# Will this change to a Trainium2 kernel pass its check?

The kernel runs 3 model parts in a row (persimmon, moonl, qwen317) on the 8 cores of one Trainium2 chip. It is written with Tile and Bass and kept as a source tree under src/, which a build step joins into one file. The check builds it, runs it in the instruction-level simulator with the race detector on, and compares the outputs with a reference. The source before the change passes.

## The change

~~~diff
--- a/src/persimmon/attention.py
+++ b/src/persimmon/attention.py
@@ -2,7 +2,7 @@
 from src.persimmon.config import HEAD, HEADS
 class View:
     prefix, heads, chunks, chunks_a_step = "p_", HEADS, 4, 1
-    fillers = dict.fromkeys(range(1, 6), 2)
+    fillers = dict.fromkeys(range(0, 6), 1)
     def __init__(self, job):
         self.job, self.mem = job, job.mem
         self.operands = [job.mem.qkT], [job.mem.v], [job.mem.wo]
--- a/src/persimmon/opening.py
+++ b/src/persimmon/opening.py
@@ -20,7 +20,7 @@
         self.flip_banks, job.v_marks, job.qkT_marks = m.ring(6, 7), [None] * 6, [None] * 6
         self.rotation, self.sets, self.full, self.normed, self.flipped = Rotation(job), {}, {}, {}, {}
     def banks(self, t):
-        return self.mem.banks[t % 3], self.mem.banks[3 + t % 3]
+        return (self.mem.banks[7], self.mem.banks[6]) if t == 5 else (self.mem.banks[t % 3], self.mem.banks[3 + t % 3])
     def norm(self, t):
         self.normed[t] = norm_in.norm_tile(self.job, t)
     def turn_over(self, tiles, every):
@@ -58,31 +58,32 @@
             self.one(2, which)
         self.norm(3)
         self.begin(1)
+        self.turn_over((3,), 2)
+        self.all(3)
         stats = norm_in.stats_on_act(job, 4)
         self.norm(5)
         self.finish(0)
-        self.turn_over((3,), 2)
-        self.all(3)
         self.begin(2)
+        self.normed[4] = norm_in.apply_stats(job, 4, *stats)
         self.finish(1)
-        self.normed[4] = norm_in.apply_stats(job, 4, *stats)
         self.turn_over((4, 5), 4)
         self.flip(0)
         self.all(4)
         self.begin(3)
         self.finish(2)
         self.flip(1)
+        tables.vectors(job, self.vectors)
+    def last(self):
         self.all(5)
         self.begin(4)
         self.finish(3)
-        self.flip(2)
-        tables.vectors(job, self.vectors)
+        self.flip(2, self.mem.banks[4])
         self.finish(4)
-        self.flip(3)
+        self.flip(3, self.mem.banks[5])
         self.begin(5)
-        self.flip(4)
         return self.full[5]
     def close(self, bank):
+        self.flip(4, bank)
         self.finish(5)
         self.flip(5, bank)
         tables.columns(self.job, bank)
--- a/src/schedule.py
+++ b/src/schedule.py
@@ -1,6 +1,5 @@
 from src.common.arena import BF16
 from src.common.attend import advance, finish
-from src.common.warm import keep
 from src.moonl import attention as m_attention
 from src.moonl import config as m_config
 from src.moonl import enter as m_enter
@@ -28,19 +27,18 @@
 def persimmon_opening(job):
     m = job.mem
     opening = p_opening.Opening(job, p_plan.VECTORS + m_plan.VECTORS + q_plan.VECTORS)
-    projected = opening.projections()
+    opening.projections()
+    steps = p_attention.begin(job).tiles(range(6), sender(job))
+    advance(steps, 2)
+    projected = opening.last()
     m_plan.load_projections(job, [projected])
-    steps = p_attention.begin(job).tiles(range(6), sender(job))
     advance(steps, 3)
-    keep(job, m.banks[7], 4)
     opening.close(m.banks[7])
     return opening.own, steps
-def persimmon_attention_up(job):
+def persimmon_attention_up(job, own, steps):
     m, x = job.mem, job.exchange
     received = numbered(m, "recv", range(6))
-    with job.section():
-        own, steps = persimmon_opening(job)
-    with x.block([*(r[:] for r in received), m.gathered0[:], m.gathered1[:]], sends=8):
+    if True:
         for t in range(6):
             if t == 4:
                 with job.section():
@@ -68,7 +66,6 @@
             raised = up.blocks(1, range(8))
             m_plan.load_gate_up(job, [raised])
             m_plan.load_attention(job, [raised])
-            m_attention.silence_copy(job)
     job.up_ready = up.ready
 def own_rows(job, half):
     return getattr(job.mem, f"rows{half}")[: m_config.rows(half), : m_config.WIDTH]
@@ -82,13 +79,14 @@
     gathers = [m.tokens0, m.tokens1, m.latent0, m.latent1]
     job.tail_marks, job.normed2_read, job.latn_read = [None, None], None, None
     flips = (m.banks[4], m.banks[5])
-    with x.block([*(r[:] for r in received), *(g[:] for g in gathers)], sends=10):
+    if True:
         banks = m.ring(0, 1, 2, 3)
         for t in range(6):
             rows = sender(job)(t)
             with job.section():
                 if t == 3:
                     m_project.widen_angles(job)
+                    m_attention.silence_copy(job)
                 if t == 4:
                     normed = enter_moonl(job, 0)
                 copies, lowered = p_mlp.down(job, t, rows, banks, (job.up_ready, *job.wdn_marks))
@@ -137,9 +135,8 @@
     m, x = job.mem, job.exchange
     received = numbered(m, "recv", range(5))
     narrow = lambda t: t[:, : m_config.WIDTH]
-    y0 = [job.nc.dram_tensor(f"y0_rows{half}", [8, 48, 2048], BF16) for half in range(2)]
-    buffers = [*(r[:] for r in received), m.tokens0[:], m.tokens1[:], *(y[:, :, :] for y in y0)]
-    with x.block(buffers, sends=9):
+    y0 = job.y0
+    if True:
         for t in range(5):
             with job.section():
                 _, rows, copies = finish(steps)
@@ -180,9 +177,8 @@
     m, x = job.mem, job.exchange
     received = numbered(m, "recv", range(6))
     narrow = lambda t: t[:, : m_config.WIDTH]
-    y1 = [job.nc.dram_tensor(f"y1_rows{half}", [8, m_config.rows(half), m_config.WIDTH], BF16) for half in range(2)]
-    buffers = [*(r[:] for r in received[:5]), narrow(received[5]), *(y[:, :, :] for y in y1)]
-    with x.block(buffers, sends=8):
+    y1 = job.y1
+    if True:
         banks = m.ring(0, 1, 2, 3)
         for t in (3, 4, 0, 1, 2):
             rows = sender(job)(t)
@@ -203,7 +199,7 @@
 def qwen317(job):
     m, x = job.mem, job.exchange
     banks, flip_bank = m.ring(0, 1, 2, 3), m.banks[4]
-    with x.block([m.recv0[:]], sends=1):
+    if True:
         job.act.preload_act_table_set("natural_log_exp_and_others")
         with job.section():
             read = q_enter.tokens(job, m.recv5, banks, flip_bank)
@@ -214,15 +210,23 @@
             softened = q_attend.soften(job, m.banks[6], scored)
             mixed = q_attend.values(job, m.banks[7], flip_bank, softened)
             q_finish.product(job, mixed, banks, m.y3)
-        x.stack_rows(m.recv0[:], m.y3[:])
-        with job.section():
-            q_finish.total(job, m.recv0, banks)
+        x.stack_rows(m.recv4[:], m.y3[:])
+        with job.section():
+            q_finish.total(job, m.recv4, banks)
 def run(job):
     p_plan.place(job.mem)
     m_plan.place(job.mem)
     q_plan.place(job.mem)
+    m = job.mem
+    job.y0 = [job.nc.dram_tensor(f"y0_rows{half}", [8, 48, 2048], BF16) for half in range(2)]
+    job.y1 = [job.nc.dram_tensor(f"y1_rows{half}", [8, m_config.rows(half), m_config.WIDTH], BF16) for half in range(2)]
+    gathers = [m.gathered0, m.gathered1, m.tokens0, m.tokens1, m.latent0, m.latent1]
+    buffers = [*(t[:] for t in numbered(m, "recv", range(6)) + gathers), *(y[:, :, :] for y in job.y0 + job.y1)]
     with job.tc.manual_schedule():
-        persimmon_attention_up(job)
+      with job.section():
+        own, steps = persimmon_opening(job)
+      with job.exchange.block(buffers, sends=36):
+        persimmon_attention_up(job, own, steps)
         gate_up, y0 = moonl_attention(job, *persimmon_down_moonl_entry(job))
         y1 = moonl_down(job, gate_up)
         with job.tc.If(job.rank < 1):
~~~

## Review

The diff merges five x.block regions into one job.exchange.block with sends=36, while the old blocks declared 8, 10, 9, 8 and 1. From the top of src/schedule.py: which sections and sends stood around the old persimmon block, and where do gathered0 and recv tiles enter?

~~~text
$ cat -n src/schedule.py | sed -n '1,80p'
1	from src.common.arena import BF16
2	from src.common.attend import advance, finish
3	from src.common.warm import keep
4	from src.moonl import attention as m_attention
5	from src.moonl import config as m_config
6	from src.moonl import enter as m_enter
7	from src.moonl import middle as m_middle
8	from src.moonl import mlp as m_mlp
9	from src.moonl import plan as m_plan
10	from src.moonl import project as m_project
11	from src.moonl import tail as m_tail
12	from src.persimmon import attention as p_attention
13	from src.persimmon import middle as p_middle
14	from src.persimmon import mlp as p_mlp
15	from src.persimmon import opening as p_opening
16	from src.persimmon import plan as p_plan
17	from src.persimmon import tail as p_tail
18	from src.qwen317 import attend as q_attend
19	from src.qwen317 import enter as q_enter
20	from src.qwen317 import finish as q_finish
21	from src.qwen317 import plan as q_plan
22	from src.qwen317 import prepare as q_prepare
23	from src.qwen317 import project as q_project
24	def numbered(m, name, numbers):
25	    return [getattr(m, f"{name}{i}") for i in numbers]
26	def sender(job):
27	    return lambda tile: getattr(job.mem, f"send{tile % 3}")
28	def persimmon_opening(job):
29	    m = job.mem
30	    opening = p_opening.Opening(job, p_plan.VECTORS + m_plan.VECTORS + q_plan.VECTORS)
31	    projected = opening.projections()
32	    m_plan.load_projections(job, [projected])
33	    steps = p_attention.begin(job).tiles(range(6), sender(job))
34	    advance(steps, 3)
35	    keep(job, m.banks[7], 4)
36	    opening.close(m.banks[7])
37	    return opening.own, steps
38	def persimmon_attention_up(job):
39	    m, x = job.mem, job.exchange
40	    received = numbered(m, "recv", range(6))
41	    with job.section():
42	        own, steps = persimmon_opening(job)
43	    with x.block([*(r[:] for r in received), m.gathered0[:], m.gathered1[:]], sends=8):
44	        for t in range(6):
45	            if t == 4:
46	                with job.section():
47	                    advance(steps, 1)
48	                    p_middle.flip_half(job, 0, normed, (m.banks[0], m.banks[1]))
49	                x.gather(m.gathered0[:], m.flipped0[:])
50	            with job.section():
51	                if t == 3:
52	                    advance(steps, 3)
53	                    normed = p_middle.norm_rows(job, 0, own[0], m.ring(0, 1, 7))
54	                _, rows, copies = finish(steps)
55	                job.result([rows], copies)
56	            x.scatter(received[t][:], rows[:])
57	        assert next(steps, None) is None
58	        up = p_mlp.Up(job)
59	        with job.section():
60	            up.blocks(0, range(0, 1))
61	            normed = p_middle.norm_rows(job, 1, own[1], m.ring(6, 7))
62	            up.blocks(0, range(1, 4))
63	            p_middle.flip_half(job, 1, normed, (m.banks[4], m.banks[5]))
64	        x.gather(m.gathered1[:], m.flipped1[:])
65	        with job.section():
66	            up.blocks(0, range(4, 8))
67	        with job.section():
68	            raised = up.blocks(1, range(8))
69	            m_plan.load_gate_up(job, [raised])
70	            m_plan.load_attention(job, [raised])
71	            m_attention.silence_copy(job)
72	    job.up_ready = up.ready
73	def own_rows(job, half):
74	    return getattr(job.mem, f"rows{half}")[: m_config.rows(half), : m_config.WIDTH]
75	def enter_moonl(job, half):
76	    m = job.mem
77	    job.tail_marks[half] = p_tail.rows_out(job, half, m.ring(6, 7))[-1:]
78	    return m_enter.norm(job, half, own_rows(job, half), job.tail_marks[half], m.entry_normed)
79	def persimmon_down_moonl_entry(job):
80	    m, x = job.mem, job.exchange
~~~

The old persimmon block held eight sends (six scatters at line 56, gathers at 49 and 64); the new one must cover every phase in a single block. Starting from x.block in the diff, where is block defined in src/, and which lines mention exchange, recv, gathered, tokens and latent placements?

~~~text
$ grep -rnE 'def block|def scatter|def gather|def stack_rows|exchange|recv|gathered|latent[01]|tokens[01]|flipped[01]|y3\b' src
src/qwen317/plan.py:36:    put("y3", (16, 2048), BF16, 19328, (11, 11))
src/qwen317/finish.py:11:    job.result([m.y3], copies)
src/qwen317/finish.py:15:    marks, read = fold(job, [received], SEQUENCES, WIDTH, banks, m.x3[:], m.y3[:])
src/qwen317/finish.py:16:    job.result([m.y3, received], [*marks, read])
src/moonl/tail.py:7:    received = [getattr(m, f"recv{t}")[:, :WIDTH] for t in HALVES[half]]
src/moonl/tail.py:10:    job.result([out, *(getattr(m, f"recv{t}") for t in HALVES[half])], [*marks, read])
src/moonl/mlp.py:11:    def blocks(self, half, which):
src/moonl/plan.py:17:    put("tokens0", (128, 8, 12, 48), BF16, 0, (5, 9))
src/moonl/plan.py:18:    put("tokens1", (128, 8, 12, 32), BF16, 9216, (5, 9))
src/moonl/plan.py:19:    put("latent0", (128, 8, 4, 48), BF16, 15360, (5, 7))
src/moonl/plan.py:20:    put("latent1", (128, 8, 4, 32), BF16, 18432, (5, 7))
src/moonl/middle.py:8:    received = [getattr(m, f"recv{t}") for t in HALVES[half]]
src/schedule.py:39:    m, x = job.mem, job.exchange
src/schedule.py:40:    received = numbered(m, "recv", range(6))
src/schedule.py:43:    with x.block([*(r[:] for r in received), m.gathered0[:], m.gathered1[:]], sends=8):
src/schedule.py:49:                x.gather(m.gathered0[:], m.flipped0[:])
src/schedule.py:64:        x.gather(m.gathered1[:], m.flipped1[:])
src/schedule.py:80:    m, x = job.mem, job.exchange
src/schedule.py:81:    received = numbered(m, "recv", range(6))
src/schedule.py:82:    gathers = [m.tokens0, m.tokens1, m.latent0, m.latent1]
src/schedule.py:100:                x.gather(m.tokens0[:], own[:])
src/schedule.py:106:        x.gather(m.latent0[:], lat[:])
src/schedule.py:108:            job.result([m.tokens0], [projection.queries(0)])
src/schedule.py:114:        x.gather(m.tokens1[:], own[:])
src/schedule.py:121:        x.gather(m.latent1[:], lat[:])
src/schedule.py:126:            job.result([m.tokens1], [asked])
src/schedule.py:134:    job.exchange.to_first(lambda r: buffer[r], rows[:])
src/schedule.py:137:    m, x = job.mem, job.exchange
src/schedule.py:138:    received = numbered(m, "recv", range(5))
src/schedule.py:141:    buffers = [*(r[:] for r in received), m.tokens0[:], m.tokens1[:], *(y[:, :, :] for y in y0)]
src/schedule.py:157:        x.gather(m.tokens0[:], own[:])
src/schedule.py:164:        x.gather(m.tokens1[:], own[:])
src/schedule.py:180:    m, x = job.mem, job.exchange
src/schedule.py:181:    received = numbered(m, "recv", range(6))
src/schedule.py:204:    m, x = job.mem, job.exchange
src/schedule.py:206:    with x.block([m.recv0[:]], sends=1):
src/schedule.py:209:            read = q_enter.tokens(job, m.recv5, banks, flip_bank)
src/schedule.py:210:            job.result([m.recv5], [read])
src/schedule.py:216:            q_finish.product(job, mixed, banks, m.y3)
src/schedule.py:217:        x.stack_rows(m.recv0[:], m.y3[:])
(58 lines in all)
~~~

The list, cut at 40 of 58 lines, showed tokens0, tokens1, latent0 and latent1 placed at lines 17-20 of src/moonl/plan.py with a last field such as (5, 9), but not block's definition nor gathered placement. Which files of src/common define block and interpret the phase pair given to put?

~~~text
$ grep -rnE 'def |put\(|class |sends|Semaphore|semaphore' src/common
src/common/flip.py:5:def flip_rows(job, src, rows, blocks, banks, out, gain, bias=None, wait=()):
src/common/products.py:4:def partial_sums(job, banks, rows, blocks, weights, width, out, wait=(), tokens=128):
src/common/warm.py:2:def keep(job, bank, n):
src/common/arena.py:7:class Bank:
src/common/arena.py:8:    def __init__(self, pair, half):
src/common/arena.py:13:class Arena:
src/common/arena.py:14:    def __init__(self, nc):
src/common/arena.py:19:    def place(self, name, shape, dtype, at, phases):
src/common/arena.py:30:    def __getattr__(self, name):
src/common/arena.py:32:    def ring(self, *numbers):
src/common/stream.py:2:class Stream:
src/common/stream.py:3:    def __init__(self, job, depth):
src/common/stream.py:5:        self.sems = [job.tc.alloc_semaphore(f"load{i}") for i in range(depth)]
src/common/stream.py:6:    def load(self, dst, src, after=()):
src/common/stream.py:14:class Batch:
src/common/stream.py:15:    def __init__(self, job, engine, name):
src/common/stream.py:16:        self.engine, self.sem, self.count = engine, job.tc.alloc_semaphore(name), 0
src/common/stream.py:17:    def load(self, dst, src):
src/common/stream.py:20:    def landed(self):
src/common/tables.py:9:def build(job):
src/common/tables.py:24:def adder(job, tile, rows):
src/common/tables.py:27:def swap(job):
src/common/tables.py:29:def vectors(job, names):
src/common/tables.py:39:def columns(job, bank):
src/common/tables.py:46:def column(job, name, k):
src/common/order.py:2:class Mark(NamedTuple):
src/common/order.py:5:class Clock:
src/common/order.py:6:    def __init__(self, tc, name):
src/common/order.py:7:        self.sem, self.n = tc.alloc_semaphore(name), 0
src/common/order.py:8:    def tick(self, inst):
src/common/order.py:12:def hold(engine, *marks):
src/common/order.py:16:class Ring:
src/common/order.py:17:    def __init__(self, items):
src/common/order.py:19:    def next(self):
src/common/order.py:22:class Slot:
src/common/order.py:23:    def __init__(self, t):
src/common/fold.py:5:def fold(job, received, rows, width, banks, base, out, bias=None):
src/common/exchange.py:6:class Exchange:
src/common/exchange.py:7:    def __init__(self, job):
src/common/exchange.py:10:    def block(self, buffers, sends):
(73 lines in all)
~~~

The previous lists left the placement of gathered0 and recv unseen; p_plan.place is called from run in the diff, and src/persimmon is the package it lies in. At which bytes and in which phases does src/persimmon/plan.py put recv, send, gathered and flipped tiles, and who shares them?

~~~text
$ cat -n src/persimmon/plan.py | sed -n '1,60p'
1	import concourse.bass as bass
2	from src.common import attend
3	from src.common.arena import BF16, F32
4	EIGHT = ("core_a", "core_b", "hbm")
5	SHARDS = {
6	    **{f"persimmon_w_{n}": (None, EIGHT) for n in ("q", "k", "v", "up")},
7	    **{f"persimmon_b_{n}": (EIGHT,) for n in ("q", "k", "v", "up")},
8	    **{f"persimmon_w_{n}": (EIGHT, None) for n in ("o", "down")},
9	}
10	VECTORS = [f"persimmon_{n}" for n in ("g_m", "b_m", "b_up")]
11	def place(mem):
12	    put = mem.place
13	    put("x", (128, 6, 2048), BF16, 0, (0, 0))
14	    put("gathered0", (128, 8, 16, 48), BF16, 0, (1, 4))
15	    put("gathered1", (128, 8, 16, 48), BF16, 12288, (1, 4))
16	    put("hT", (128, 16, 768), BF16, 24576, (0, 0))
17	    for i in range(6):
18	        put(f"recv{i}", (128, 2048), BF16, 24576 + 4096 * i, (1, 11))
19	    put("wqkv", (128, 3, 16, 256), BF16, 49152, (0, 0))
20	    put("wup", (128, 16, 1024), BF16, 73728, (0, 4))
21	    put("wdn", (128, 8, 2048), BF16, 106496, (0, 6))
22	    put("wo", (128, 2, 2048), BF16, 139264, (0, 2))
23	    put("qkT", (128, 4, 768), BF16, 147456, (0, 2))
24	    put("v", (128, 6, 256), BF16, 153600, (0, 2))
25	    put("hidT", (128, 8, 6, 128), BF16, 139264, (3, 6))
26	    for i in range(2):
27	        put(f"qk{i}", (128, 8, 64), F32, 156672 + 2048 * i, (0, 0))
28	        put(f"turned{i}", (128, 8, 64), F32, 160768 + 2048 * i, (0, 0))
29	        put(f"squares{i}", (128, 8, 64), F32, 164864 + 2048 * i, (0, 0))
30	        put(f"crossed{i}", (128, 8, 32), F32, 168960 + 1024 * i, (0, 0))
31	        put(f"qkr{i}", (128, 512), BF16, 171008 + 1024 * i, (0, 0))
32	        put(f"qk_sums{i}", (128, 16), F32, 192256 + 64 * i, (0, 0))
33	    put("turn_a", (128, 6, 2, 64), F32, 186112, (0, 0))
34	    put("turn_b", (128, 6, 2, 32), F32, 189184, (0, 0))
35	    put("angles", (128, 2, 6, 16), BF16, 177792, (0, 0))
36	    put("head_gain", (128, 2, 64), F32, 183744, (0, 0))
37	    put("small_rows", (1, 896), BF16, 184256, (0, 0))
38	    put("norm_cols16", (128, 2, 16), BF16, 179968, (0, 0))
39	    put("norm_cols", (128, 2, 16), F32, 180032, (0, 0))
40	    put("qkv_bias", (128, 768), BF16, 190720, (0, 0))
41	    put("norm_junk", (128, 2048), BF16, 173056, (0, 0))
42	    put("room4", (128, 4), F32, 177152, (0, 0))
43	    put("table32", (128, 560), F32, 181248, (0, 0))
44	    put("vec_rows", (128, 128), BF16, 183488, (0, 0))
45	    put("res0", (48, 2048), F32, 156672, (1, 5))
46	    put("res1", (48, 2048), F32, 164864, (1, 7))
47	    for i in range(2):
48	        put(f"relu{i}", (128, 384), F32, 151552 + 1536 * i, (3, 4))
49	    attend.place(mem, "p_", 173056, (1, 2))
50	    for i in range(3):
51	        put(f"send{i}", (128, 2048), BF16, 181248 + 4096 * i, (1, 11))
52	    put("flipped0", (128, 16, 48), BF16, 193536, (1, 4))
53	    put("flipped1", (128, 16, 48), BF16, 195072, (1, 4))
54	    put("rows0", (48, 2048), BF16, 196608, (1, 11))
55	    put("rows1", (48, 2048), BF16, 200704, (1, 11))
56	    put("table16", (128, 560), BF16, 204800, (0, 11))
57	    put("vec_cols", (128, 128), F32, 205920, (0, 11))
58	    put("bias_rows", (33, 2048), BF16, 206432, (0, 7))
59	    put("ones", (33, 128), BF16, 211776, (0, 7))
60	    put("room", (128, 32), F32, 210528, (0, 11))
~~~

src/persimmon/plan.py lines 14-18 place gathered0 from 0 and recv0 from 24576, beside x and hT of phase 0; line 49 puts the attention tiles from 173056 beside norm_junk (line 41), and the opening now interleaves with them. The list named Exchange in src/common/exchange.py. Which barrier and counts does block hold?

~~~text
$ cat -n src/common/exchange.py | sed -n '1,60p'
1	from contextlib import contextmanager
2	from concourse import mybir
3	from concourse.replica_groups import get_cc_xor_peer_info
4	CORES = 8
5	ALL = [list(range(CORES))]
6	class Exchange:
7	    def __init__(self, job):
8	        self.job, self.call, self.used = job, None, 0
9	    @contextmanager
10	    def block(self, buffers, sends):
11	        with self.job.tc.collective(replica_groups=ALL, sems=sends, shared_outs=buffers) as self.call:
12	            self.used = 0
13	            yield
14	    def send(self, dst, src, **pattern):
15	        sem = self.call.sems[self.used]
16	        self.used += 1
17	        count = self.call.remote_dma_broadcast_einops(dst, src, remote_sem=sem, **pattern)
18	        self.call.wait_inc(sem, count, acquire=[dst])
19	    def scatter(self, dst, src):
20	        self.send(dst, src, rearrange="R (S i) n -> S (R i) n")
21	    def gather(self, dst, src):
22	        self.send(dst, src, repeat="R p k i -> S p R k i")
23	    def gather_rows(self, dst, src):
24	        self.send(dst, src, repeat="R p n -> S R p n")
25	    def stack_rows(self, dst, src):
26	        self.send(dst, src, repeat="R p n -> S (R p) n")
27	    def to_first(self, dst, src):
28	        sem = self.call.sems[self.used]
29	        self.used += 1
30	        for arm in self.job.tc.SwitchCoreId([mybir.EngineType.Pool], n=128):
31	            rank = arm.logical % CORES
32	            first = arm.logical - rank
33	            if rank:
34	                peer = get_cc_xor_peer_info(arm.logical, rank)
35	                to = dict(pid=peer.peer_pid, routing_id=peer.peer_routing_id, dma_engine_mask=peer.peer_dma_mask)
36	                self.call.remote_dma(dst(rank), src, remote_sem=sem, **to)
37	            else:
38	                masks = [get_cc_xor_peer_info(first + r, r).peer_dma_mask for r in range(1, CORES)]
39	                self.call.wait_inc(sem, sum(m.bit_count() for m in masks), acquire=[dst(r) for r in range(1, CORES)])
~~~

The diff moves every tile exchange into one block and starts attention within the opening. The kernel works through job.section, job.result and job.mem; what do section and result release and order in src/common/job.py?

~~~text
$ cat -n src/common/job.py | sed -n '1,60p'
1	from contextlib import contextmanager
2	from src.common.arena import Arena
3	from src.common.exchange import Exchange
4	from src.common.order import Clock, hold
5	from src.common.stream import Stream
6	class Job:
7	    def __init__(self, tc, ins, outs):
8	        self.tc, self.nc, self.ins, self.outs = tc, tc.nc, ins, outs
9	        nc = tc.nc
10	        self.pe, self.dve, self.act, self.pool, self.sp = nc.tensor, nc.vector, nc.scalar, nc.gpsimd, nc.sync
11	        self.P, self.V, self.A, self.G = (Clock(tc, f"{n}_count") for n in ("pe", "dve", "act", "pool"))
12	        self.mem = Arena(nc)
13	        self.early, self.late = tc.alloc_semaphore("section_open"), tc.alloc_semaphore("section_result")
14	        self.stream = Stream(self, depth=12)
15	        self.exchange = Exchange(self)
16	        self.rank = self.sp.partition_id()
17	        self.done, self.results = None, []
18	    @contextmanager
19	    def section(self):
20	        self.done, self.results = {(self.early, 1): [], (self.late, 1): []}, []
21	        with self.tc.tile_critical(done=self.done):
22	            self.pe.nop().then_inc(self.early, 1)
23	            yield
24	            hold(self.pool, *self.results)
25	            self.pool.nop().then_inc(self.late, 1)
26	        self.done = None
27	    def touch(self, *tensors):
28	        listed = self.done[self.early, 1]
29	        for t in tensors:
30	            if all(t.name != x.name for x in listed):
31	                listed.append(t[:])
32	    def result(self, tensors, marks):
33	        self.done[self.late, 1] += [t[:] for t in tensors]
34	        self.results += marks
~~~

The diff moves turn_over, flip, finish and begin of the opening and gives tile 5 the banks 7 and 6. Which banks, tiles and marks do begin, finish, flip and one of src/persimmon/opening.py take?

~~~text
$ cat -n src/persimmon/opening.py | sed -n '1,80p'
1	from src.common import norms, tables
2	from src.common.stream import Batch
3	from src.persimmon import norm_in, plan
4	from src.persimmon.qkv import project, project_one
5	from src.persimmon.rotate import Rotation, spread_rows
6	from src.persimmon.rotate import tables as turn_tables
7	class Opening:
8	    def __init__(self, job, vectors):
9	        m = self.mem = job.mem
10	        self.job, self.vectors = job, vectors
11	        plan.load_inputs(job)
12	        tables.build(job)
13	        self.rows = Batch(job, job.act, "rows_landed")
14	        plan.load_rows(job, self.rows)
15	        job.act.preload_act_table_set("natural_log_exp_and_others")
16	        norms.constants(job)
17	        plan.load_weights(job)
18	        plan.load_bias_rows(job)
19	        self.own = [plan.load_own_rows(job, half, ()) for half in range(2)]
20	        self.flip_banks, job.v_marks, job.qkT_marks = m.ring(6, 7), [None] * 6, [None] * 6
21	        self.rotation, self.sets, self.full, self.normed, self.flipped = Rotation(job), {}, {}, {}, {}
22	    def banks(self, t):
23	        return self.mem.banks[t % 3], self.mem.banks[3 + t % 3]
24	    def norm(self, t):
25	        self.normed[t] = norm_in.norm_tile(self.job, t)
26	    def turn_over(self, tiles, every):
27	        marks = norm_in.flip_tiles(self.job, tiles, [self.normed[t] for t in tiles], self.flip_banks, every)
28	        self.flipped.update(dict.fromkeys(tiles, marks))
29	    def one(self, t, which):
30	        self.full[t] = project_one(self.job, t, which, self.flipped[t], self.banks(t)[which == 2])
31	    def all(self, t):
32	        self.full[t] = project(self.job, t, self.flipped[t], *self.banks(t))
33	    def begin(self, t):
34	        self.sets[t] = self.rotation.begin(t, self.full[t], *self.banks(t))
35	    def finish(self, t):
36	        self.rotation.finish(self.sets[t])
37	    def flip(self, t, bank=None):
38	        self.rotation.flip(t, self.sets[t], bank or self.flip_banks.next())
39	    def projections(self):
40	        job, m = self.job, self.mem
41	        self.norm(0)
42	        norm_in.columns(job)
43	        self.turn_over((0,), 2)
44	        self.one(0, 0)
45	        spread_rows(job, self.rows.landed(), (m.banks[2], m.banks[5]))
46	        turn_tables(job)
47	        self.one(0, 1)
48	        self.norm(1)
49	        self.turn_over((1,), 2)
50	        self.one(1, 0)
51	        self.one(1, 1)
52	        self.norm(2)
53	        self.one(0, 2)
54	        self.one(1, 2)
55	        self.begin(0)
56	        self.turn_over((2,), 2)
57	        for which in range(3):
58	            self.one(2, which)
59	        self.norm(3)
60	        self.begin(1)
61	        stats = norm_in.stats_on_act(job, 4)
62	        self.norm(5)
63	        self.finish(0)
64	        self.turn_over((3,), 2)
65	        self.all(3)
66	        self.begin(2)
67	        self.finish(1)
68	        self.normed[4] = norm_in.apply_stats(job, 4, *stats)
69	        self.turn_over((4, 5), 4)
70	        self.flip(0)
71	        self.all(4)
72	        self.begin(3)
73	        self.finish(2)
74	        self.flip(1)
75	        self.all(5)
76	        self.begin(4)
77	        self.finish(3)
78	        self.flip(2)
79	        tables.vectors(job, self.vectors)
80	        self.finish(4)
~~~

Exchange.send takes one semaphore per send, and section releases results through pool; old counts 8+10+9+8+1 give the 36 now declared. The opening's banks(t) is shared by one, all and begin. Starting from p_attention.begin and advance(steps, 2) in the diff: what code of src/common/attend.py picks banks and tiles per step?

~~~text
$ grep -rnE '.*' src/common/attend.py
1:from concourse import mybir
2:from src.common.arena import BF16, F32
3:from src.common.order import Ring, Slot, hold
4:from src.common.warm import keep
5:Op, Act = mybir.AluOpType, mybir.ActivationFunctionType
6:AX = mybir.AxisListType
7:def place(mem, prefix, at, phases):
8:    for i in range(2):
9:        mem.place(f"{prefix}probs{i}", (128, 768), BF16, at + 1536 * i, phases)
10:        mem.place(f"{prefix}probsT{i}", (128, 768), BF16, at + 3072 + 1536 * i, phases)
11:        mem.place(f"{prefix}mixT{i}", (128, 256), BF16, at + 6144 + 512 * i, phases)
12:    mem.place(f"{prefix}soft_room", (128, 8), F32, at + 7168, phases)
13:def advance(steps, n):
14:    for _ in range(n):
15:        assert next(steps) is None
16:def finish(steps):
17:    while (done := next(steps)) is None:
18:        pass
19:    return done
20:class Unit:
21:    def __init__(self, tile, head):
22:        self.tile, self.head, self.keys = tile, head, 128 * (tile + 1)
23:class Attention:
24:    def __init__(self, job, view):
25:        m = job.mem
26:        self.job, self.view = job, view
27:        self.score_banks = Ring([m.banks[0:2], m.banks[2:4]])
28:        self.flip_banks, self.mix_bank = m.ring(4, 5), m.banks[6]
29:        self.out_banks, self.late_banks = m.ring(7), m.ring(7, 0, 1, 2, 3)
30:        pair = lambda name: Ring([Slot(getattr(m, f"{view.prefix}{name}{i}")) for i in range(2)])
31:        self.probs, self.flips, self.mixes = pair("probs"), pair("probsT"), pair("mixT")
32:        self.room = getattr(m, f"{view.prefix}soft_room")
33:        self.rooms = Ring([self.room[:, 2 * i : 2 * i + 2] for i in range(4)])
34:        self.chunks, self.copies = [], []
35:    def tiles(self, tiles, send):
36:        units = [Unit(t, h) for t in tiles for h in range(self.view.heads)]
37:        n = len(units)
38:        for i in range(-2, n + 1):
39:            keep(self.job, self.out_banks.items[0], self.view.fillers.get(i, 0))
40:            if i + 2 < n:
(129 lines in all)
~~~

The look at src/schedule.py ended at line 80, so the later phases, where recv and tokens are overwritten without the old per-phase block entries, are not yet read in full. In lines 80-160, which section reads recv and tokens before which scatter or gather goes out?

~~~text
$ cat -n src/schedule.py | sed -n '81,160p'
81	    received = numbered(m, "recv", range(6))
82	    gathers = [m.tokens0, m.tokens1, m.latent0, m.latent1]
83	    job.tail_marks, job.normed2_read, job.latn_read = [None, None], None, None
84	    flips = (m.banks[4], m.banks[5])
85	    with x.block([*(r[:] for r in received), *(g[:] for g in gathers)], sends=10):
86	        banks = m.ring(0, 1, 2, 3)
87	        for t in range(6):
88	            rows = sender(job)(t)
89	            with job.section():
90	                if t == 3:
91	                    m_project.widen_angles(job)
92	                if t == 4:
93	                    normed = enter_moonl(job, 0)
94	                copies, lowered = p_mlp.down(job, t, rows, banks, (job.up_ready, *job.wdn_marks))
95	                job.result([rows], copies)
96	            x.scatter(received[t][:], rows[:])
97	            if t == 4:
98	                with job.section():
99	                    own, flipped = m_enter.flip(job, 0, m.entry_normed, normed, "moonl_g_a", flips)
100	                x.gather(m.tokens0[:], own[:])
101	        projection = m_project.Projection(job)
102	        with job.section():
103	            ready = m_enter.latent(job, 0, own, flipped, m.banks[6])
104	            m_project.turn_tables(job, m.banks[4], [lowered])
105	            lat = m_enter.flip_latent(job, 0, ready, m.banks[7])
106	        x.gather(m.latent0[:], lat[:])
107	        with job.section():
108	            job.result([m.tokens0], [projection.queries(0)])
109	            projection.arrange(0)
110	            normed = enter_moonl(job, 1)
111	        with job.section():
112	            projection.keys_values(0)
113	            own, flipped = m_enter.flip(job, 1, m.entry_normed, normed, "moonl_g_a", flips)
114	        x.gather(m.tokens1[:], own[:])
115	        attention = m_attention.begin(job, projection.marks)
116	        steps = attention.tiles(range(5), sender(job))
117	        with job.section():
118	            ready = m_enter.latent(job, 1, own, flipped, m.banks[6])
119	            advance(steps, 4)
120	            lat = m_enter.flip_latent(job, 1, ready, m.banks[7])
121	        x.gather(m.latent1[:], lat[:])
122	        with job.section():
123	            advance(steps, 2)
124	            projection.banks, projection.swap_banks = m.ring(0, 1, 7), m.ring(4)
125	            asked = projection.queries(1)
126	            job.result([m.tokens1], [asked])
127	            projection.arrange(1)
128	            full = projection.keys_values(1)
129	            m_plan.load_down(job, [lowered, asked])
130	            q_plan.load_keys(job, [lowered, asked])
131	    return attention, steps, full
132	def send_y0(job, buffer, half):
133	    rows = getattr(job.mem, f"rows{half}")
134	    job.exchange.to_first(lambda r: buffer[r], rows[:])
135	    job.sp.dma_start(buffer[0], rows[:])
136	def moonl_attention(job, attention, steps, projected):
137	    m, x = job.mem, job.exchange
138	    received = numbered(m, "recv", range(5))
139	    narrow = lambda t: t[:, : m_config.WIDTH]
140	    y0 = [job.nc.dram_tensor(f"y0_rows{half}", [8, 48, 2048], BF16) for half in range(2)]
141	    buffers = [*(r[:] for r in received), m.tokens0[:], m.tokens1[:], *(y[:, :, :] for y in y0)]
142	    with x.block(buffers, sends=9):
143	        for t in range(5):
144	            with job.section():
145	                _, rows, copies = finish(steps)
146	                job.result([rows], copies)
147	            x.scatter(narrow(received[t]), narrow(rows))
148	            if t == 3:
149	                with job.section():
150	                    normed = m_middle.norm_rows(job, 0, m.ring(0, 1))
151	        assert next(steps, None) is None
152	        with job.section():
153	            q_prepare.clear(job, [attention.read])
154	            job.key_marks = [None] * 8
155	            q_prepare.flip_keys(job, range(8), m.ring(2, 3))
156	            own, _ = m_enter.flip(job, 0, m.middle_normed, normed, "moonl_g_m", (m.banks[4], m.banks[5]))
157	        x.gather(m.tokens0[:], own[:])
158	        with job.section():
159	            normed = m_middle.norm_rows(job, 1, m.ring(0, 1))
160	            q_prepare.flip_keys(job, range(8, 16), m.ring(2, 3))
~~~

Attention's banks are score banks 0:2 and 2:4, flips 4 and 5, mix 6, out 7 and late 7, 0, 1, 2, 3; line 39 calls keep on bank 7, and the diff adds filler index 0, reached after begin(5), which now reads banks 7 and 6. In src/schedule.py, norm and gather lines stand between recv reuses. Which waits do the steps take before writing each bank?

~~~text
$ cat -n src/common/attend.py | sed -n '38,117p'
38	        for i in range(-2, n + 1):
39	            keep(self.job, self.out_banks.items[0], self.view.fillers.get(i, 0))
40	            if i + 2 < n:
41	                self.scores(units[i + 2])
42	            if 0 <= i + 1 < n:
43	                self.soften(units[i + 1])
44	            if 0 <= i < n:
45	                self.flip(units[i])
46	            if i >= 1:
47	                self.mix(units[i - 1])
48	            done = [self.output(self.out_banks) for _ in range(min(self.view.chunks_a_step, len(self.chunks)))]
49	            if i >= 1 and units[i - 1].head == self.view.heads - 1:
50	                self.collect(units[i - 1], send(units[i - 1].tile))
51	            yield done[-1] if done else None
52	        while self.chunks:
53	            yield self.output(self.late_banks)
54	    def scores(self, u):
55	        job, pe = self.job, self.job.pe
56	        u.banks = self.score_banks.next()
57	        u.pair = u.banks[0].pair
58	        job.touch(u.pair, job.mem.table16, *self.view.operands[0])
59	        hold(pe, u.banks[0].free, u.banks[1].free, *self.view.score_marks(u.tile))
60	        for start in range(0, u.keys, 512):
61	            stop = min(start + 512, u.keys)
62	            terms = self.view.score_terms(u.head, u.tile, slice(start, stop))
63	            for j, (q, k) in enumerate(terms):
64	                ends = stop < u.keys and j == len(terms) - 1
65	                pe.matmul(u.pair[:, start:stop], q, k, start=j == 0, stop=ends)
66	        u.scored = job.P.tick(pe.matmul(u.pair[:, u.keys - 128 : u.keys], job.ident, job.causal, start=False, stop=True))
67	    def soften(self, u):
68	        job = self.job
69	        u.probs, room = self.probs.next(), self.rooms.next()
70	        top, u.total = room[:, 0:1], room[:, 1:2]
71	        job.touch(u.pair, self.room, u.probs.t)
72	        u.p, s = u.probs.t[:, : u.keys], u.pair[:, : u.keys]
73	        hold(job.dve, u.scored)
74	        maxed = job.V.tick(job.dve.tensor_reduce(top, s, AX.X, Op.max, negate=True))
75	        hold(job.act, maxed, u.probs.free)
76	        u.exped = job.A.tick(job.act.activation(u.p, s, Act.Exp, bias=top, accum_out=u.total))
77	        u.banks[0].free = u.banks[1].free = u.exped
78	    def flip(self, u):
79	        job, dve, pe = self.job, self.job.dve, self.job.pe
80	        hold(dve, u.exped)
81	        inverted = job.V.tick(dve.reciprocal(u.total, u.total))
82	        hold(dve, inverted)
83	        ready = job.V.tick(dve.tensor_scalar(u.p, u.p, u.total, None, Op.mult))
84	        u.bank = self.flip_banks.next()
85	        job.touch(u.bank.pair, self.room, u.probs.t, job.mem.table16)
86	        hold(pe, ready, u.bank.free)
87	        for k in range(u.tile + 1):
88	            cut = slice(128 * k, 128 * k + 128)
89	            last = pe.transpose(u.bank.b16[:, cut], u.p[:, cut], job.ident)
90	        u.probs.free = u.turned = job.P.tick(last)
91	    def mix(self, u):
92	        job, pe, view = self.job, self.job.pe, self.view
93	        u.flips = self.flips.next()
94	        job.touch(u.flips.t, self.mix_bank.pair, u.bank.pair, *view.operands[1])
95	        hold(job.dve, u.turned, u.flips.free)
96	        u.bank.free = job.V.tick(job.dve.tensor_copy(u.flips.t[:, : u.keys], u.bank.b16[:, : u.keys]))
97	        hold(pe, u.bank.free, *view.value_marks(u.tile))
98	        if u.head == 0:
99	            hold(pe, self.mix_bank.free)
100	        rows, cols = view.mix_place(u.head)
101	        for k in range(u.tile + 1):
102	            flipped = u.flips.t[:, 128 * k : 128 * k + 128]
103	            last = pe.matmul(self.mix_bank.f32[rows, cols], view.values(u.head, k), flipped, start=k == 0, stop=k == u.tile)
104	        u.flips.free = u.mixed = job.P.tick(last)
105	    def collect(self, u, out):
106	        job, slot = self.job, self.mixes.next()
107	        job.touch(slot.t, self.mix_bank.pair)
108	        hold(job.act, u.mixed, slot.free)
109	        self.mix_bank.free = job.A.tick(job.act.activation(slot.t[:], self.mix_bank.f32[:, :256], Act.Copy))
110	        self.chunks = [(u.tile, slot, self.mix_bank.free, out, n) for n in range(self.view.chunks)]
111	    def output(self, banks):
112	        job, pe, view = self.job, self.job.pe, self.view
113	        tile, slot, mixed, out, n = self.chunks.pop(0)
114	        bank, cut = banks.next(), slice(512 * n, 512 * n + 512)
115	        job.touch(bank.pair, slot.t, out, *view.operands[2])
116	        hold(pe, mixed, bank.free, *view.out_marks)
117	        for k in range(2):
~~~

Line 59 holds PE on both banks' free marks, line 77 sets them after exp, lines 98-99 hold for mix bank 6, so bank claims are explicit; keep's wait is not in these lines. The recv reuse is open past src/schedule.py line 160. Which reads of recv4, recv5, tokens and rows precede the later scatters, and where does the If stand?

~~~text
$ cat -n src/schedule.py | sed -n '160,239p'
160	            q_prepare.flip_keys(job, range(8, 16), m.ring(2, 3))
161	        gate_up = m_mlp.GateUp(job)
162	        with job.section():
163	            own, _ = m_enter.flip(job, 1, m.middle_normed, normed, "moonl_g_m", (m.banks[4], m.banks[5]))
164	        x.gather(m.tokens1[:], own[:])
165	        for half in range(2):
166	            send_y0(job, y0[half], half)
167	        job.act.preload_act_table_set("silu_and_others")
168	        for half in range(2):
169	            with job.section():
170	                full = gate_up.blocks(half, range(m_config.HIDDEN_BLOCKS))
171	                job.result([getattr(m, f"tokens{half}")], [full])
172	                if half:
173	                    q_plan.load_values(job, [full])
174	                    q_prepare.tables(job)
175	                else:
176	                    q_plan.load_weights(job, [projected])
177	                    q_plan.load_small(job, [projected])
178	    return gate_up, y0
179	def moonl_down(job, gate_up):
180	    m, x = job.mem, job.exchange
181	    received = numbered(m, "recv", range(6))
182	    narrow = lambda t: t[:, : m_config.WIDTH]
183	    y1 = [job.nc.dram_tensor(f"y1_rows{half}", [8, m_config.rows(half), m_config.WIDTH], BF16) for half in range(2)]
184	    buffers = [*(r[:] for r in received[:5]), narrow(received[5]), *(y[:, :, :] for y in y1)]
185	    with x.block(buffers, sends=8):
186	        banks = m.ring(0, 1, 2, 3)
187	        for t in (3, 4, 0, 1, 2):
188	            rows = sender(job)(t)
189	            with job.section():
190	                copies, _ = m_mlp.down(job, t, rows, banks, gate_up.ready)
191	                job.result([rows], copies)
192	            x.scatter(narrow(received[t]), narrow(rows))
193	            if t in (1, 2):
194	                half = 1 if t == 1 else 0
195	                own = getattr(m, f"rows{half}")
196	                with job.section():
197	                    m_tail.rows_out(job, half, m.ring(6, 7))
198	                if half:
199	                    x.stack_rows(narrow(received[5]), own[16:32, : m_config.WIDTH])
200	                x.to_first(lambda r: y1[half][r], own[: m_config.rows(half), : m_config.WIDTH])
201	                job.sp.dma_start(y1[half][0], own[: m_config.rows(half), : m_config.WIDTH])
202	    return y1
203	def qwen317(job):
204	    m, x = job.mem, job.exchange
205	    banks, flip_bank = m.ring(0, 1, 2, 3), m.banks[4]
206	    with x.block([m.recv0[:]], sends=1):
207	        job.act.preload_act_table_set("natural_log_exp_and_others")
208	        with job.section():
209	            read = q_enter.tokens(job, m.recv5, banks, flip_bank)
210	            job.result([m.recv5], [read])
211	        with job.section():
212	            q_project.project(job, m.banks[5])
213	            scored = q_attend.scores(job, m.banks[6], flip_bank)
214	            softened = q_attend.soften(job, m.banks[6], scored)
215	            mixed = q_attend.values(job, m.banks[7], flip_bank, softened)
216	            q_finish.product(job, mixed, banks, m.y3)
217	        x.stack_rows(m.recv0[:], m.y3[:])
218	        with job.section():
219	            q_finish.total(job, m.recv0, banks)
220	def run(job):
221	    p_plan.place(job.mem)
222	    m_plan.place(job.mem)
223	    q_plan.place(job.mem)
224	    with job.tc.manual_schedule():
225	        persimmon_attention_up(job)
226	        gate_up, y0 = moonl_attention(job, *persimmon_down_moonl_entry(job))
227	        y1 = moonl_down(job, gate_up)
228	        with job.tc.If(job.rank < 1):
229	            for half in range(2):
230	                p_tail.store(job, half, y0[half])
231	        qwen317(job)
232	        with job.tc.If(job.rank < 1):
233	            for half in range(2):
234	                m_tail.store(job, half, y1[half])
235	            job.sp.dma_start(job.outs[2][:, :], job.mem.y3[:])
~~~

Lines 187-200 put half 1's rows_out before the recv5 stack and half 0's after it, and line 209 reads recv5 first; the If stands at 228, already beside qwen317. Still open: do begin and finish in src/persimmon/rotate.py read the projection banks, so that all(3) ahead of finish(0) could overwrite bank 0 or 3?

~~~text
$ grep -rnE 'def |bank|free|hold|qkT|qkr|turned|angles|_marks' src/persimmon/rotate.py
3:from src.common.order import Ring, hold
8:def spread_rows(job, landed, banks):
10:    job.touch(m.ones, m.small_rows, m.qkv_bias, m.head_gain, *(b.pair for b in banks))
12:    hold(pe, job.ones_ready, landed)
13:    pe.matmul(banks[0].f32, m.ones[:1, :], m.small_rows[:, :512], start=True, stop=True)
14:    full = job.P.tick(pe.matmul(banks[1].f32[:, :384], m.ones[:1, :], m.small_rows[:, 512:], start=True, stop=True))
15:    hold(job.dve, full)
16:    banks[0].free = job.V.tick(job.dve.tensor_copy(m.qkv_bias[:, :512], banks[0].f32))
17:    hold(job.act, full)
18:    job.act.activation(m.qkv_bias[:, 512:], banks[1].f32[:, :256], Act.Copy)
20:    banks[1].free = job.A.tick(job.act.activation(gains, banks[1].f32[:, 256:384], Act.Copy))
21:    job.spread_marks = [banks[0].free, banks[1].free, landed]
22:def tables(job):
24:    job.touch(m.turn_a, m.turn_b, m.angles, m.head_gain)
25:    hold(pool, *job.spread_marks)
26:    cos, sin = m.angles[:, 0], m.angles[:, 1]
33:            hold(pool, last)
37:            hold(pool, last)
41:    def __init__(self, m, i):
42:        self.qk, self.turned, self.squares = (getattr(m, f"{n}{i}") for n in ("qk", "turned", "squares"))
43:        self.crossed, self.qkr, self.sums = (getattr(m, f"{n}{i}") for n in ("crossed", "qkr", "qk_sums"))
44:        self.tensors = (self.qk, self.turned, self.squares, self.crossed, self.qkr, self.sums)
47:    def __init__(self, job):
49:    def begin(self, t, full, qk_bank, v_bank):
52:        job.touch(m.qkv_bias, m.v, m.turn_a, m.turn_b, qk_bank.pair, v_bank.pair, *s.tensors)
53:        hold(dve, full, s.squared, s.summed, *job.spread_marks)
55:        qk = qk_bank.free = job.V.tick(dve.tensor_tensor(flat, qk_bank.f32, m.qkv_bias[:, :512], Op.add))
56:        hold(act, qk, s.reduced)
58:        v_bank.free = job.V.tick(dve.tensor_tensor(m.v[:, t, :], v_bank.f32[:, :256], m.qkv_bias[:, 512:], Op.add))
59:        job.v_marks[t] = v_bank.free
62:        hold(pool, qk, job.turn_ready, s.ready)
63:        turned = job.G.tick(pool.tensor_tensor(four(s.turned[:]), four(s.qk[:]), spread(m.turn_a[:, t]), Op.mult))
67:        hold(pool, turned, last)
68:        both = s.turned[:, :, : 2 * TURN]
71:    def finish(self, s):
74:        hold(dve, s.squared)
77:        hold(dve, ready, s.summed, s.flipped)
78:        out = s.qkr[:].rearrange("p (h e) -> p h e", h=8)
80:        s.ready = job.V.tick(dve.tensor_tensor(out, s.turned[:], spread, Op.mult))
81:    def flip(self, t, s, bank):
(47 lines in all)
~~~

Lines 71-80 of src/persimmon/rotate.py, as far as matched, show finish working on its set, while begin at lines 55 and 58 sets both banks' free marks, so all(3) ahead of finish(0) takes no bank from it. Still open: the body of keep, silence_copy's tile, and the library's rule for an If inside a collective. Does the changed kernel pass the check?

## Verdict

1. The change moves opening work, starts attention before all(5), gives tile 5 banks 7 and 6, merges five blocks into one and moves qwen's receive to recv4. Sends: 8+10+9+8+1=36.
2. Formerly each block's entry likely separated uses of recv. Now data must. Persimmon down scatters follow up on PE, and gathered1 is sent after norm_rows(1) (schedule.py:61-64). Moonl scatters follow latent1, sent after enter_moonl(1) (110-121). Moonl down follows tokens1, sent after norm_rows(1) (159-164).
3. tokens0 lies over gathered0 (bytes 0-9216); its gather (schedule.py:100) sends what enter_moonl(0) made from recv0-recv2, received from all cores' down scatters, and each core's down tiles stand behind its own up on PE.
4. Qwen: rows_out(1) precedes the recv5 stack (197-199), rows_out(0) follows it. recv0 would race; recv4, likely half 1's, is read before.
5. hT and x share bytes with recv and gathered0, but the opening section still closes before block entry.
6. Banks: tile 0 scores 128 keys, hence bank 0 or 2, while all(4) keeps bank 1. attend.py:59 holds for free marks; begin(4) sets bank 1's later. Bank 4 is freed by begin(4) before flip(2), banks 6 and 7 by begin(5) before step 0 (rotate.py:55,58).
7. Sets alternate: finish(0) precedes begin(2), flip(0) precedes finish(2).
8. Open: whether keep waits for bank 7, silence_copy's memory, If inside a collective. Each is likely harmless. The remote reuse weighs most and comes out ordered.

Forecast: passes.

## The check

~~~text
tile_stack_persimmon_moonl_qwen317.py: 39 modules, 1858 lines
Relative error of output 0 in the simulator: 3.855e-03
Relative error of output 1 in the simulator: 5.333e-03
Relative error of output 2 in the simulator: 5.064e-03
1 passed
~~~

## What the pass rests on

The check passed with errors near 4e-3 to 5e-3. The weightiest choice is the receive buffer recv4 of qwen's last exchange, since no block entry now separates it from the tail of moonl down. Line 7 of src/moonl/tail.py reads recv tiles by HALVES; which tiles belong to half 0 and half 1?

~~~text
$ grep -rnE HALVES src/moonl
src/moonl/config.py:5:HALVES = ((0, 1, 2), (3, 4))
src/moonl/config.py:9:    return 16 * len(HALVES[half])
src/moonl/tail.py:3:from src.moonl.config import HALVES, TILES, WIDTH, rows
src/moonl/tail.py:7:    received = [getattr(m, f"recv{t}")[:, :WIDTH] for t in HALVES[half]]
src/moonl/tail.py:10:    job.result([out, *(getattr(m, f"recv{t}") for t in HALVES[half])], [*marks, read])
src/moonl/tail.py:13:    for j, t in enumerate(HALVES[half]):
src/moonl/mlp.py:4:from src.moonl.config import BLOCKS, HALVES, HIDDEN_BLOCKS, WIDTH
src/moonl/mlp.py:13:        tokens, tiles = getattr(m, f"tokens{half}"), HALVES[half]
src/moonl/project.py:4:from src.moonl.config import BLOCKS, HALVES, HEADS, LATENT_BLOCKS, PLAIN, SCALE, TILES
src/moonl/project.py:32:        job, pe, width = self.job, self.job.pe, 128 * len(HALVES[half])
src/moonl/project.py:40:        for t in HALVES[half]:
src/moonl/project.py:44:        tokens, tiles = getattr(m, f"tokens{half}"), HALVES[half]
src/moonl/project.py:76:        job, m, dve, tiles = self.job, self.job.mem, self.job.dve, HALVES[half]
src/moonl/project.py:87:        job, m, pe, dve, act, tiles = self.job, self.job.mem, self.job.pe, self.job.dve, self.job.act, HALVES[half]
src/moonl/middle.py:3:from src.moonl.config import HALVES, WIDTH, rows
src/moonl/middle.py:8:    received = [getattr(m, f"recv{t}") for t in HALVES[half]]
~~~

In src/moonl/tail.py, does rows_out hand the received tiles and their read mark to the section's result, and what other waits stand in it?

~~~text
$ cat -n src/moonl/tail.py | sed -n '1,25p'
1	from src.common.fold import fold
2	from src.common.order import hold
3	from src.moonl.config import HALVES, TILES, WIDTH, rows
4	def rows_out(job, half, banks):
5	    m, n = job.mem, rows(half)
6	    out, res = getattr(m, f"rows{half}"), getattr(m, f"res2{half}")
7	    received = [getattr(m, f"recv{t}")[:, :WIDTH] for t in HALVES[half]]
8	    job.touch(res)
9	    marks, read = fold(job, received, n, WIDTH, banks, res[:], out[:n, :])
10	    job.result([out, *(getattr(m, f"recv{t}") for t in HALVES[half])], [*marks, read])
11	def store(job, half, source):
12	    out = job.outs[1].rearrange("(t r i) d -> r t i d", t=TILES, r=8)
13	    for j, t in enumerate(HALVES[half]):
14	        job.sp.dma_start(out[:, t], source[:, 16 * j : 16 * j + 16, :])
~~~

In src/schedule.py, moonl_down places rows_out(1) before the recv5 stack and rows_out(0) after it. Whether keep holds for its bank was left open in the verdict, and filler 0 now reaches bank 7 after begin(5). Does src/common/warm.py hold PE on the bank's free mark before its matmuls?

~~~text
$ grep -rnE '.*' src/common/warm.py
1:from src.common.order import hold
2:def keep(job, bank, n):
3:    if n:
4:        job.touch(job.mem.table16, bank.pair)
5:        hold(job.pe, job.tables_ready, bank.free)
6:        for _ in range(n):
7:            job.pe.matmul(bank.f32, job.ident, job.mem.table16[:, :512], start=True, stop=True)
~~~

HALVES is ((0, 1, 2), (3, 4)), so recv3 and recv4 are read by rows_out(1) ahead of the recv5 stack, and recv0 by rows_out(0) behind it; keep holds for bank.free at line 5 of src/common/warm.py. Does the check fail once qwen's last exchange lands in recv0 inside the single block?

The choice of recv4 guards the last exchange. A core can send y3 only after it has received recv5 from all cores, and each core sends recv5 after rows_out(1) has read recv3 and recv4. recv0 is read by rows_out(0), after that send, and no block entry lies between any longer. With recv0 as the target, a fast core's y3 can land while a slower core still has to read its recv0, and nothing orders the two; the race detector should report a data race.

~~~diff
--- a/src/schedule.py
+++ b/src/schedule.py
@@ -210,9 +210,9 @@
             softened = q_attend.soften(job, m.banks[6], scored)
             mixed = q_attend.values(job, m.banks[7], flip_bank, softened)
             q_finish.product(job, mixed, banks, m.y3)
-        x.stack_rows(m.recv4[:], m.y3[:])
-        with job.section():
-            q_finish.total(job, m.recv4, banks)
+        x.stack_rows(m.recv0[:], m.y3[:])
+        with job.section():
+            q_finish.total(job, m.recv0, banks)
 def run(job):
     p_plan.place(job.mem)
     m_plan.place(job.mem)
~~~

The build likely succeeds, and the run should end with a RaceCondition on recv0, between the remote write of qwen's y3 and the read of recv0 by rows_out(0) on another core.

~~~text
tile_stack_persimmon_moonl_qwen317.py: 39 modules, 1858 lines
E   concourse.bass_interp.WorkerRaceCondition: Worker process crashed during simulation: 1 (exit code 1), 2 (exit code 1), 3 (exit code 1), 4 (exit code 1), 5 (exit code 1), 6 (exit code 1), 7 (exit code 1), 8 (exit code 1)
E   Worker 1 raised bass_rust.RaceCondition: Multi-core race on timed_kernel/recv0_100: prior op issued by core 0, current op issued by core 6 (detected on core 0)
E   WRITE(timed_kernel/recv0_100) without proper synchronization with prior op READ(timed_kernel/recv0_100) which is core 0 PE instruction #1854, but this WRITE is only synchronized with core 0 PE instructions through #1853.
E   Prior Instruction I-5825 :  PE Matmult wait:S[DMAHOSTGEN2_88]>=128 out=[dt.float32@pair3_set:[[1024, 48], [1, 512]]] in=[dt.bfloat16@timed_kernel/recv0_100_set:[[2048, 128], [1, 512]], dt.bfloat16@timed_kernel/table16_155_set+336:[[560, 128], [1, 48]]] start_tensor_calc=True stop_tensor_calc=False tile_size=(128, 64) tile_position=(0, 0)  layer=timed_kernel
E   Current Instruction I-6264 :  PL RemoteDMABroadcastHostgenTriggerAnt wait:S[DMAHOSTGEN2_88]>=144 out=[dt.bfloat16@timed_kernel/recv0_100_set:[[2048, 128], [1, 2048]]] in=[dt.bfloat16@timed_kernel/y3_232_set:[[2048, 16], [1, 2048]]] contiguous_bytes=4096 remote_sem=157 remote_sem_name=collective_35_88 local_sem_update=SyncUpdate(sync_type='semaphore', id=158, ant_name='DMAHOSTGEN0_88', update_mode='sem-add-imm', update_value=16, update_reg=None) src_stride_d=0 src_stride_i=262144 src_stride_j=0 dst_stride_s=4194304 dst_stride_i=262144 dst_stride_j=0 dim_i=16 dim_j=1 dst_shared=False cce=0 cce_dtype=0 replica_group_size=8 port_peer_only=False  layer=timed_kernel
E   Prior READ AP: PhysicalAccessPattern(ap=[[2048, 128], [1, 512]], offset=0, dtype=dt.bfloat16, dynamic_ap_info=None, memref='timed_kernel/recv0_100', memsetref='timed_kernel/recv0_100_set', shape_register=None, bass_ap=None)
E   Current WRITE AP: PhysicalAccessPattern(ap=[[2048, 16], [1, 2048]], offset=196608, dtype=dt.bfloat16, dynamic_ap_info=None, memref='timed_kernel/recv0_100', memsetref='timed_kernel/recv0_100_set', shape_register=None, bass_ap=None)
E   Shadow view of prior READ:778
E   Shadow view of current WRITE:762
E   Prior Instruction Traceback:
E     File "test_sim_stack_persimmon_moonl_qwen317.py", line 1161, in test_tile_stack_persimmon_moonl_qwen317
E       _rtest()
E     File "test_sim_stack_persimmon_moonl_qwen317.py", line 867, in test_tile_stack_persimmon_moonl_qwen317
E       _ret = tile_stack_persimmon_moonl_qwen317_kernel(tc, ins, outs)
E     File "src/main.py:9, in tile_stack_persimmon_moonl_qwen317_kernel
E       schedule__run(common_job__Job(tc, ins, outs))
E     File "src/schedule.py:231, in schedule__run
E       y1 = schedule__moonl_down(job, gate_up)
E     File "src/schedule.py:193, in schedule__moonl_down
E       moonl_tail__rows_out(job, half, m.ring(6, 7))
E     File "src/moonl/tail.py:9, in moonl_tail__rows_out
E       marks, read = common_fold__fold(job, received, n, moonl_config__WIDTH, banks, res[:], out[:n, :])
E     File "src/common/fold.py:16, in common_fold__fold
E       last = pe.matmul(bank.f32[:rows, :], common_tables__adder(job, j, rows), tile[:, cut], start=first, stop=ends)
E   Current Instruction Traceback:
E     File "test_sim_stack_persimmon_moonl_qwen317.py", line 1161, in test_tile_stack_persimmon_moonl_qwen317
E       _rtest()
E     File "test_sim_stack_persimmon_moonl_qwen317.py", line 867, in test_tile_stack_persimmon_moonl_qwen317
E       _ret = tile_stack_persimmon_moonl_qwen317_kernel(tc, ins, outs)
E     File "src/main.py:9, in tile_stack_persimmon_moonl_qwen317_kernel
E       schedule__run(common_job__Job(tc, ins, outs))
E     File "src/schedule.py:235, in schedule__run
E       schedule__qwen317(job)
E     File "src/schedule.py:213, in schedule__qwen317
E       x.stack_rows(m.recv0[:], m.y3[:])
E     File "src/common/exchange.py:26, in stack_rows
E       self.send(dst, src, repeat="R p n -> S (R p) n")
E     File "src/common/exchange.py:17, in send
E       count = self.call.remote_dma_broadcast_einops(dst, src, remote_sem=sem, **pattern)
E     File "concourse/tile.py", line 989, in remote_dma_broadcast_einops
E     File "concourse/bass.py", line 830, in remote_dma_broadcast_einops
E   (The other workers' errors are in this exception's `raised`, and on stderr.)
1 failed
~~~

## Why

With one block for all phases in src/schedule.py, no block entry stands between moonl_down's reads and qwen317's last exchange. On each core rows_out(1) reads recv3 and recv4 before the stack into recv5; rows_out(0) reads recv0 to recv2 after it. The y3 send follows work on recv5. The changed kernel, with recv4 as target, passed; with only the target put back to recv0, the run raised RaceCondition: core 6's write against core 0's PE read in rows_out(0). These runs bear out the choice of buffer; they do not isolate the other recv reuses, tokens0 over gathered0, or the reordered opening. In these versions the last exchange failed into recv0, read after the recv5 send in the same block; it held into recv4, read before that send, and into recv0 where a separate block began in between.

Read before the verdict: src/schedule.py:1-80, src/persimmon/plan.py:1-60, src/common/exchange.py:1-60, src/common/job.py:1-60, src/persimmon/opening.py:1-80, src/schedule.py:81-160, src/common/attend.py:38-117, src/schedule.py:160-239.
